# Will this change to a Trainium2 kernel pass its check?

The kernel runs 3 model parts in a row (opt, t5dec, granited) on the 8 cores of one Trainium2 chip. It is written with Tile and Bass and kept as a source tree under src/, which a build step joins into one file. The check builds it, runs it in the instruction-level simulator with the race detector on, and compares the outputs with a reference. The source before the change passes.

## The change

~~~diff
--- a/src/common/vectors.py
+++ b/src/common/vectors.py
@@ -1,10 +1,10 @@
 from src.common.consts import boot, const
 from src.common.kit import BF16, F32, G, J, P
 class ByFeature:
-    def __init__(self, kit, vectors):
-        self.kit, self.count = kit, {name: v.shape[0] for name, v in vectors.items()}
+    def __init__(self, kit, name, vectors, ring):
+        self.kit, self.name, self.count = kit, name, {name: v.shape[0] for name, v in vectors.items()}
         self.rows = J * sum(self.count.values())
-        self.raw = kit.arena.tile("row", [self.rows, 4 * P], BF16, 1)
+        self.raw = kit.arena.place(f"raw_{name}", kit.arena.plan[ring][0], [self.rows, 4 * P], BF16)
         at = 0
         for name, v in vectors.items():
             n = J * self.count[name]
@@ -16,7 +16,7 @@
         cols = self.raw[:].rearrange("n (p g) -> n g p", g=G)
         for g in range(G):
             kit.nc.tensor.transpose(ps[:, g * rows : (g + 1) * rows], cols[:, g, :], kit.ident[:rows, :rows])
-        out = const(kit, "v_features", [P, rows // J, J * G], F32)
+        out = const(kit, f"v_{self.name}", [P, rows // J, J * G], F32)
         kit.nc.vector.tensor_copy(out=out[:].rearrange("p n (j g) -> p (n j) g", g=G), in_=ps[:, : G * rows].rearrange("p (g n) -> p n g", g=G))
         at, parts = 0, {}
         for name, n in self.count.items():
--- a/src/opt/chain.py
+++ b/src/opt/chain.py
@@ -8,15 +8,17 @@
 from src.opt.config import CHUNKS, EPS, LAYERS, SCALE
 class Opt:
     def __init__(self, kit):
-        self.kit, self.xs, self.v, self.done, self.result = kit, None, None, Counter(), {}
+        self.kit, self.xs, self.v, self.done, self.result = kit, None, {}, Counter(), {}
         self.stage = Counter()
         self.hids = Permits(2)
     def own_tokens(self):
-        yield from self.kit.stream.need("optxown")
-        yield lambda: self.done[0, "projected"] > 0
+        yield from self.kit.stream.need("optown")
         self.xs = intake.own_tokens(self.kit)
     def take_vectors(self, v):
-        kit, self.v = self.kit, v
+        kit = self.kit
+        self.v |= v
+        if "b_q" not in v:
+            return
         b = const(kit, "o_bq8", [P, LAYERS, 2], F32)
         kit.nc.vector.tensor_scalar(out=b[:], in0=v["b_q"], scalar1=SCALE, scalar2=None, op0=ALU.mult)
         v["b_q"] = b
@@ -32,7 +34,6 @@
         return (yield from residual.share(self.kit, CHUNK, h, c))
     def added(self, c, l, step, bias, m, name):
         kit, tiles = self.kit, range(m.shape[1])
-        yield lambda: self.xs is not None
         new = residual.own(kit, CHUNK, 2 * c + step)
         residual.add_bias(kit, CHUNK, self.xs[c], self.v[bias][:, l, :], new)
         reads = [m, *kit.stream.tiles[name]]
@@ -42,10 +43,11 @@
     def chain(self, c):
         kit, s, done = self.kit, self.kit.stream, self.done
         for l in range(LAYERS):
-            if l:
+            if l or c:
+                yield lambda: self.xs is not None
                 h = yield from self.normed(c, l, "g_a", "b_a")
             else:
-                h = yield from intake.normed(kit, c, lambda: self.v and (self.v["g_a"][:, 0, :], self.v["b_a"][:, 0, :]))
+                h = yield from intake.normed(kit, lambda: (self.v["g_a"][:, 0, :], self.v["b_a"][:, 0, :]))
             yield lambda: l == 0 or done[l - 1, "attended"] == CHUNKS
             if c == 0:
                 self.cache = attention.Cache(kit)
--- a/src/opt/intake.py
+++ b/src/opt/intake.py
@@ -5,25 +5,19 @@
 from src.common.weave import Soon
 from src.opt.config import CHUNKS, EPS
 OWN = CHUNKS * CHUNK.n
-STAGED = [("row", 0), ("t_ck", 0), ("t_cv", 0)]
-def rows(kit, c):
-    ring, k = STAGED[c]
-    tile = kit.arena.place(f"x_rows{c}", kit.arena.plan[ring][k], [P, D], BF16)
-    src = kit.ins["opt_x"][c * P : (c + 1) * P, :]
-    kit.stream.fill(tile, [(tile[:, a : a + D // 2], src[:, a : a + D // 2]) for a in (0, D // 2)])
+WARM = 36
+def first_rows(kit):
+    tile = kit.arena.place("x_rows", kit.arena.plan["t_ck"][0], [P, D], BF16)
+    kit.stream.fill(tile, [(tile[:, a : a + D // 2], kit.ins["opt_x"][:P, a : a + D // 2]) for a in (0, D // 2)])
     return tile
 def own_rows(kit):
     raw = kit.arena.place("x_raw", kit.arena.plan["o_hid"][0], [OWN, D], BF16)
     x, pid = kit.ins["opt_x"], kit.nc.sync.partition_id()
     spans = [(0, FIRST, 0), (FIRST, CHUNK.n - FIRST, CORES * FIRST)] + [(c * CHUNK.n, CHUNK.n, c * P) for c in (1, 2)]
-    for at, own, first in spans:
-        kit.nc.sync.dma_start(out=raw[at : at + own, :], in_=x[bass.ds(pid * own + first, own), :])
+    kit.stream.fill(raw, [(raw[at : at + own, :], x[bass.ds(pid * own + first, own), :]) for at, own, first in spans])
     return raw
-def plan(kit, *names):
-    for n in names:
-        kit.stream.plan(f"optx{n}", 0, lambda n=n: own_rows(kit) if n == "own" else rows(kit, n))
 def own_tokens(kit):
-    raw, ps, out = kit.stream.get("optxown"), kit.arena.turn(), []
+    raw, ps, out = kit.stream.get("optown"), kit.arena.turn(), []
     for k, cols in enumerate(by_feature(raw[:])):
         kit.flip(ps[:, k * OWN : (k + 1) * OWN], cols)
     turned = ps[:, : 16 * OWN].rearrange("p (k c i) -> p c k i", c=CHUNKS, i=CHUNK.n)
@@ -32,20 +26,24 @@
         kit.nc.vector.tensor_copy(out=CHUNK.grid(x[:]), in_=turned[:, c])
         out.append(x)
     return out
-def normed(kit, c, gain_bias):
-    nc, out = kit.nc, kit.boxes.full(c)
-    yield from kit.stream.need(f"optx{c}")
-    x = kit.stream.get(f"optx{c}")
+def warm(kit):
+    acc = kit.arena.acc()
+    for n in range(WARM):
+        kit.nc.tensor.matmul(acc[:, :P], lhsT=kit.ident[:], rhs=kit.ident[:], start=True, stop=True)
+def normed(kit, gain_bias):
+    nc, out = kit.nc, kit.boxes.full(0)
+    yield from kit.stream.need("optx")
+    x = kit.stream.get("optx")
     norm.rows(kit, x[:], EPS)
     yield Soon(5.5)
-    yield lambda: gain_bias() is not None
+    warm(kit)
     gain, bias = gain_bias()
-    order, cols, slots = kit.ident if c else kit.order_0, by_feature(x[:]), CHUNK.slots(out)
+    cols, slots = by_feature(x[:]), CHUNK.slots(out)
     for first in range(0, len(cols), 4):
         acc, tiles = kit.arena.acc(), range(first, first + 4)
         parts = [acc[:, (k - first) * P : (k - first + 1) * P] for k in tiles]
         for k, part in zip(tiles, parts):
-            kit.mm(part, cols[k], order[:])
+            kit.mm(part, cols[k], kit.order_0[:])
         for k, part in zip(tiles, parts):
             g, b = gain[:, k : k + 1], bias[:, k : k + 1]
             if first % 8:
--- a/src/opt/weights.py
+++ b/src/opt/weights.py
@@ -1,17 +1,18 @@
 from src.common import vectors
 from src.common.kit import G, J, P
-def features(kit):
-    return {n: kit.ins["opt_" + n] for n in ("g_a", "b_a", "b_o", "g_m", "b_m", "b_down")}
+FIRST_VECTORS = ("g_a", "b_a")
+def features(kit, first):
+    return {n: kit.ins["opt_" + n] for n in (FIRST_VECTORS if first else ("b_o", "g_m", "b_m", "b_down"))}
 def biases(kit):
-    i = kit.ins
-    rows = [i["opt_" + n].rearrange("l (a p) -> (l a) p", p=P) for n in ("b_q", "b_k", "b_v")]
-    parts = [vectors.interleaved(kit, "b_up", i["opt_b_up"]), vectors.transposed(kit, "b_qkv", rows)]
-    yield [next(p) for p in parts]
-    up, cols = [next(p) for p in parts]
-    v = {"b_up": up}
-    for n, name in enumerate(("b_q", "b_k", "b_v")):
-        v[name] = cols[:, 4 * n : 4 * n + 4].rearrange("p (l a) -> p l a", a=2)
-    yield v
+    rows = [kit.ins["opt_" + n].rearrange("l (a p) -> (l a) p", p=P) for n in ("b_q", "b_k", "b_v")]
+    part = vectors.transposed(kit, "b_qkv", rows)
+    yield next(part)
+    cols = next(part)
+    yield {n: cols[:, 4 * a : 4 * a + 4].rearrange("p (l a) -> p l a", a=2) for a, n in enumerate(("b_q", "b_k", "b_v"))}
+def hidden_biases(kit):
+    part = vectors.interleaved(kit, "b_up", kit.ins["opt_b_up"])
+    yield next(part)
+    yield {"b_up": next(part)}
 def by_feature(w):
     return w.rearrange("(j p g) n -> p j (g n)", j=J, g=G)
 def square(kit, w):
--- a/src/schedule.py
+++ b/src/schedule.py
@@ -37,7 +37,7 @@
     def __init__(self, kit):
         self.kit = kit
         consts.identity(kit)
-        self.features = ByFeature(kit, opt_weights.features(kit) | t5_weights.features(kit))
+        self.features = ByFeature(kit, "first", opt_weights.features(kit, True), "n_sq")
         self.biases = opt_weights.biases(kit)
         next(self.biases)
         consts.make(kit)
@@ -46,12 +46,10 @@
         self.loads()
     def loads(self):
         kit = self.kit
-        intake.plan(kit, 0)
-        opt_weights.plan_attention(kit, 0, "vk")
-        intake.plan(kit, "own", 1)
-        opt_weights.plan_attention(kit, 0, "q")
-        intake.plan(kit, 2)
-        opt_weights.plan_attention(kit, 0, "o")
+        kit.stream.plan("optx", 0, lambda: intake.first_rows(kit))
+        opt_weights.plan_attention(kit, 0, "v")
+        kit.stream.plan("optown", 0, lambda: intake.own_rows(kit))
+        opt_weights.plan_attention(kit, 0, "kqo")
         opt_weights.plan_up(kit, 0)
         kit.stream.plan("slower", 0, kit.stream.slower)
         t5_weights.plan_source_weights(kit)
@@ -73,13 +71,19 @@
         for c in (1, 2):
             w.add(lambda c=c: CHUNKS + self.opt.stage[c], self.opt.chain(c))
         w.add(LATE, self.turn_vectors())
-        w.add(LATE, self.opt.own_tokens())
+        w.add(CHUNKS - 1, self.opt.own_tokens())
         w.add(LATE, self.outputs())
         w.run()
     def turn_vectors(self):
-        self.vectors = self.features.turn()
-        yield
-        self.opt.take_vectors(self.vectors | next(self.biases))
+        kit = self.kit
+        yield 1.9
+        self.opt.take_vectors(self.features.turn() | next(self.biases))
+        features = ByFeature(kit, "features", opt_weights.features(kit, False) | t5_weights.features(kit), "row")
+        biases = opt_weights.hidden_biases(kit)
+        next(biases)
+        yield 12.0
+        self.vectors = features.turn()
+        self.opt.take_vectors(self.vectors | next(biases))
     def prepare(self):
         kit = self.kit
         yield lambda: self.opt.done[0, "projected"] == 3
~~~

## Review

The diff edits Opt.chain in src/opt/chain.py so that chunks 1 and 2 of layer 0 take normed from own tokens instead of from staged rows. Reading the file around those hunks: what do own_tokens, take_vectors, added, normed and chain wait for, and which steps after the changed lines use self.v or self.xs?

~~~text
$ cat -n src/opt/chain.py | sed -n '1,80p'
1	from collections import Counter
2	from src.common import norm, residual
3	from src.common.consts import const
4	from src.common.groups import CHUNK
5	from src.common.kit import ALU, BF16, F32, P
6	from src.common.weave import Permits
7	from src.opt import attention, ffn, intake, weights
8	from src.opt.config import CHUNKS, EPS, LAYERS, SCALE
9	class Opt:
10	    def __init__(self, kit):
11	        self.kit, self.xs, self.v, self.done, self.result = kit, None, None, Counter(), {}
12	        self.stage = Counter()
13	        self.hids = Permits(2)
14	    def own_tokens(self):
15	        yield from self.kit.stream.need("optxown")
16	        yield lambda: self.done[0, "projected"] > 0
17	        self.xs = intake.own_tokens(self.kit)
18	    def take_vectors(self, v):
19	        kit, self.v = self.kit, v
20	        b = const(kit, "o_bq8", [P, LAYERS, 2], F32)
21	        kit.nc.vector.tensor_scalar(out=b[:], in0=v["b_q"], scalar1=SCALE, scalar2=None, op0=ALU.mult)
22	        v["b_q"] = b
23	    def passed(self, l, *names):
24	        for n in names:
25	            self.done[l, n] += 1
26	            if self.done[l, n] == CHUNKS:
27	                self.kit.stream.free(f"opt{l}{n}")
28	    def normed(self, c, l, gain, bias):
29	        h = self.kit.arena.tile("h_own", [P, CHUNK.width], BF16, c)
30	        pair = lambda: (self.v[gain][:, l, :], self.v[bias][:, l, :])
31	        yield from norm.layer_norm(self.kit, CHUNK, self.xs[c][:], pair, EPS, h[:], c)
32	        return (yield from residual.share(self.kit, CHUNK, h, c))
33	    def added(self, c, l, step, bias, m, name):
34	        kit, tiles = self.kit, range(m.shape[1])
35	        yield lambda: self.xs is not None
36	        new = residual.own(kit, CHUNK, 2 * c + step)
37	        residual.add_bias(kit, CHUNK, self.xs[c], self.v[bias][:, l, :], new)
38	        reads = [m, *kit.stream.tiles[name]]
39	        rows = yield from residual.send_sums(kit, CHUNK, [m[:, a, :] for a in tiles], kit.stream.get(name), reads, c)
40	        self.stage[c] += 1
41	        self.xs[c] = residual.fold(kit, CHUNK, rows, new, new)
42	    def chain(self, c):
43	        kit, s, done = self.kit, self.kit.stream, self.done
44	        for l in range(LAYERS):
45	            if l:
46	                h = yield from self.normed(c, l, "g_a", "b_a")
47	            else:
48	                h = yield from intake.normed(kit, c, lambda: self.v and (self.v["g_a"][:, 0, :], self.v["b_a"][:, 0, :]))
49	            yield lambda: l == 0 or done[l - 1, "attended"] == CHUNKS
50	            if c == 0:
51	                self.cache = attention.Cache(kit)
52	            names = [f"opt{l}{n}" for n in "qkv"]
53	            yield from s.need(*names)
54	            bias = {n: self.v[n][:, l, :] for n in ("b_q", "b_k", "b_v")}
55	            q = yield from attention.project(kit, h, c, [s.get(n) for n in names], bias, self.cache)
56	            done[l, "projected"] += 1
57	            self.passed(l, *"qkv")
58	            yield lambda: done[l, "projected"] > c
59	            mix = yield from attention.mix(kit, q, c, self.cache)
60	            done[l, "attended"] += 1
61	            yield from s.need(f"opt{l}o")
62	            yield from self.added(c, l, 1, "b_o", mix, f"opt{l}o")
63	            self.passed(l, "o")
64	            h = yield from self.normed(c, l, "g_m", "b_m")
65	            yield from s.need(f"opt{l}up")
66	            yield self.hids.free
67	            slot = self.hids.take()
68	            hid = yield from ffn.hidden(kit, h, s.get(f"opt{l}up"), self.v["b_up"][:, l, :], slot)
69	            self.passed(l, "up")
70	            yield from s.need(f"opt{l}down")
71	            yield from self.added(c, l, 0, "b_down", hid, f"opt{l}down")
72	            self.hids.give(slot)
73	            self.passed(l, "down")
74	        self.result[c] = self.xs[c]
~~~

Line 58 lets chunk c mix once done projected exceeds c; lines 50-51 build attention.Cache when c is 0; lines 29-32 show that normed writes h_own and calls residual.share. The diff places x_rows on plan t_ck index 0. Reading src/opt/attention.py, called at lines 51, 55 and 59: where do the Cache, project and mix tiles lie?

~~~text
$ cat -n src/opt/attention.py | sed -n '1,80p'
1	from src.common.attend import attend
2	from src.common.groups import CHUNK
3	from src.common.kit import ACT, ALU, BF16, P
4	from src.common.project import feature_major
5	from src.opt.config import COLS, SCALE
6	class Cache:
7	    def __init__(self, kit):
8	        self.k = kit.arena.tile("o_k", [P, 2, 384], BF16)
9	        self.v = kit.arena.tile("o_v", [P, 3, COLS], BF16)
10	def project(kit, h, c, w, bias, cache):
11	    nc, arena = kit.nc, kit.arena
12	    slots = CHUNK.slots(h)
13	    q = arena.tile("q", [P, 2, P], BF16, c)
14	    vt = arena.tile("o_vt", [P, 2, P], BF16, c)
15	    for name, mat in zip("vkq", (w[2], w[1], w[0])):
16	        acc = arena.acc()
17	        parts = [acc[:, a * P : (a + 1) * P] for a in range(2)]
18	        for a, part in enumerate(parts):
19	            feature_major(kit, CHUNK.tokens(part), mat, a * P, slots)
20	        for a, part in enumerate(parts):
21	            b = bias["b_" + name][:, a : a + 1]
22	            if name == "v":
23	                nc.vector.tensor_scalar(out=vt[:, a, :], in0=part, scalar1=b, scalar2=None, op0=ALU.add)
24	            else:
25	                out, scale = (q[:, a, :], SCALE) if name == "q" else (cache.k[:, a, c * P : (c + 1) * P], 1.0)
26	                nc.scalar.activation(out=out, in_=part, func=ACT.Identity, scale=scale, bias=b)
27	        yield
28	    tp = arena.turn()
29	    for a in range(2):
30	        kit.flip(tp[:, a * P : (a + 1) * P], vt[:, a, :])
31	    kit.evac(cache.v[:, c, :], tp[:, :COLS])
32	    yield 0.5
33	    return q
34	def mix(kit, q, c, cache):
35	    out = kit.arena.tile("mix", [P, 2, P], BF16, c)
36	    value = lambda j, head: cache.v[:, j, 64 * head : 64 * head + 64]
37	    yield kit.scores.free
38	    permit = kit.scores.take()
39	    yield from attend(kit, permit, q, cache.k, value, c + 1, kit.causal if c else kit.causal_0, out)
40	    kit.scores.give(permit)
41	    return out
~~~

Attention.py line 26 applies scale SCALE and then bias b_q to q, so b_q must arrive prescaled. Lines 8-9 and 13-14 name the tiles but not where they lie. Chain.py line 22 stores o_bq8 in v; after the diff self.v is another dict filled before that store. Over src/: where are SCALE, b_q, o_bq8 and self.v set or read, and does anything else put the scaled bias in?

~~~text
$ grep -rnE 'SCALE|b_q|bq8|self\.v\b|take_vectors|self\.vectors' src
src/schedule.py:80:        self.vectors = self.features.turn()
src/schedule.py:82:        self.opt.take_vectors(self.vectors | next(self.biases))
src/schedule.py:86:        self.t5 = T5(kit, self.vectors)
src/schedule.py:92:        granite = Granite(self.kit, self.vectors["granite"][:, 0, :])
src/t5dec/self_attention.py:5:from src.t5dec.config import COLS, SCALE
src/t5dec/self_attention.py:15:            kit.nc.scalar.activation(out=out, in_=part, func=ACT.Copy, scale=SCALE)
src/t5dec/config.py:2:SCALE = 0.125
src/t5dec/memory.py:8:        self.v = kit.arena.tile("t_cv", [P, CORES, COLS], BF16)
src/t5dec/memory.py:27:        kit.evac(self.v[:, b, :], acc[:, :COLS])
src/t5dec/cross_attention.py:7:from src.t5dec.config import COLS, SCALE, SOURCE
src/t5dec/cross_attention.py:16:    kit.nc.scalar.activation(out=q[:], in_=part, func=ACT.Copy, scale=SCALE)
src/opt/chain.py:8:from src.opt.config import CHUNKS, EPS, LAYERS, SCALE
src/opt/chain.py:11:        self.kit, self.xs, self.v, self.done, self.result = kit, None, None, Counter(), {}
src/opt/chain.py:18:    def take_vectors(self, v):
src/opt/chain.py:19:        kit, self.v = self.kit, v
src/opt/chain.py:20:        b = const(kit, "o_bq8", [P, LAYERS, 2], F32)
src/opt/chain.py:21:        kit.nc.vector.tensor_scalar(out=b[:], in0=v["b_q"], scalar1=SCALE, scalar2=None, op0=ALU.mult)
src/opt/chain.py:22:        v["b_q"] = b
src/opt/chain.py:30:        pair = lambda: (self.v[gain][:, l, :], self.v[bias][:, l, :])
src/opt/chain.py:37:        residual.add_bias(kit, CHUNK, self.xs[c], self.v[bias][:, l, :], new)
src/opt/chain.py:48:                h = yield from intake.normed(kit, c, lambda: self.v and (self.v["g_a"][:, 0, :], self.v["b_a"][:, 0, :]))
src/opt/chain.py:54:            bias = {n: self.v[n][:, l, :] for n in ("b_q", "b_k", "b_v")}
src/opt/chain.py:68:            hid = yield from ffn.hidden(kit, h, s.get(f"opt{l}up"), self.v["b_up"][:, l, :], slot)
src/opt/config.py:4:SCALE = 0.125
src/opt/attention.py:5:from src.opt.config import COLS, SCALE
src/opt/attention.py:9:        self.v = kit.arena.tile("o_v", [P, 3, COLS], BF16)
src/opt/attention.py:25:                out, scale = (q[:, a, :], SCALE) if name == "q" else (cache.k[:, a, c * P : (c + 1) * P], 1.0)
src/opt/weights.py:7:    rows = [i["opt_" + n].rearrange("l (a p) -> (l a) p", p=P) for n in ("b_q", "b_k", "b_v")]
src/opt/weights.py:8:    parts = [vectors.interleaved(kit, "b_up", i["opt_b_up"]), vectors.transposed(kit, "b_qkv", rows)]
src/opt/weights.py:12:    for n, name in enumerate(("b_q", "b_k", "b_v")):
src/shards.py:6:    "opt_b_q": (None, ALL),
~~~

The list shows one scaling of the bias, chain.py lines 20-22, kept as a write to v; attention.py line 26 adds the bias unscaled, so self.v after the merge holds raw b_q from weights.py. Hazard one is q with an eightfold bias (0.125 in opt/config.py line 4). In reference.py: is opt_b_q applied before scaling, is it random or zero, and what tolerance applies?

~~~text
$ grep -rnE 'b_q|0\.125|tol|random|normal|allclose|bias|b_k|zeros|scale' reference.py
4:3. Three Granite-3-style layers in a row, one new token for each of 32 sequences with a cache; scaled residual adds.
10:def _draw(key, shape, scale, shift):
11:    return (shift + scale * jax.random.normal(key, shape, jnp.float32)).astype(jnp.bfloat16)
18:    ks = jax.random.split(jax.random.key(0), 48)
19:    return {'opt_x': _draw(ks[0], (384, 2048), 1.0, 0.0), 'opt_g_a': _draw(ks[1], (2, 2048), 0.1, 1.0), 'opt_b_a': _draw(ks[2], (2, 2048), 0.1, 0.0), 'opt_w_q': _draw(ks[3], (2, 2048, 2048), 0.028726, 0.0), 'opt_b_q': _draw(ks[4], (2, 2048), 0.1, 0.0), 'opt_w_k': _draw(ks[5], (2, 2048, 2048), 0.028726, 0.0), 'opt_b_
21:def _ln(v, gain, bias, eps):
23:    return c * jax.lax.rsqrt(jnp.mean(c * c, axis=-1, keepdims=True) + eps) * gain + bias
33:def _opt(x, g_a, b_a, w_q, b_q, w_k, b_k, w_v, b_v, w_o, b_o, g_m, b_m, w_up, b_up, w_down, b_down):
34:    x, g_a, b_a, w_q, b_q, w_k, b_k, w_v, b_v, w_o, b_o, g_m, b_m, w_up, b_up, w_down, b_down = (a.astype(jnp.float32) for a in (x, g_a, b_a, w_q, b_q, w_k, b_k, w_v, b_v, w_o, b_o, g_m, b_m, w_up, b_up, w_down, b_down))
37:        q = (h @ w_q[i] + b_q[i]).reshape(384, 32, 1, 64)
38:        k = (h @ w_k[i] + b_k[i]).reshape(384, 32, 64)
40:        s = jnp.einsum('tkge,rke->kgtr', q, k) * 0.125
59:    s = jnp.einsum('tkge,rke->kgtr', q, k) * 0.125
69:    s = jnp.einsum('tkge,rke->kgtr', q, k) * 0.125
90:        s = jnp.einsum('bkge,bkse->bkgs', q, keys) * 0.125
100:def reference(opt_x, opt_g_a, opt_b_a, opt_w_q, opt_b_q, opt_w_k, opt_b_k, opt_w_v, opt_b_v, opt_w_o, opt_b_o, opt_g_m, opt_b_m, opt_w_up, opt_b_up, opt_w_down, opt_b_down, t5dec_mem, t5dec_g_a, t5dec_w_q, t5dec_w_k, t5dec_w_v, t5dec_w_o, t5dec_g_c, t5dec_w_cq, t5dec_w_ck, t5dec_w_cv, t5dec_w_co, t5dec_g_m, t5dec_w
101:    y0 = _opt(opt_x, opt_g_a, opt_b_a, opt_w_q, opt_b_q, opt_w_k, opt_b_k, opt_w_v, opt_b_v, opt_w_o, opt_b_o, opt_g_m, opt_b_m, opt_w_up, opt_b_up, opt_w_down, opt_b_down)
~~~

The diff gives the schedule numeric yields 1.9 and 12.0, gives intake.py and chain.py new needs on optx and optown, and chain.py imports Permits from src.common.weave. Reading src/common/weave.py: what does a yielded number or callable mean, and can a numeric yield resume a thread before or after another thread reads self.v entries?

~~~text
$ cat -n src/common/weave.py | sed -n '1,80p'
1	class Soon(float):
2	    pass
3	class Task:
4	    def __init__(self, gen, rank):
5	        self.gen, self.rank, self.ready, self.cond, self.soon = gen, rank, 0.0, None, False
6	    def runnable(self):
7	        return self.cond is None or self.cond()
8	class Weaver:
9	    def __init__(self, kit):
10	        self.kit, self.now, self.tasks = kit, 0.0, []
11	    def add(self, rank, gen):
12	        task = Task(gen, rank if callable(rank) else lambda: rank)
13	        task.ready = self.now
14	        self.tasks.append(task)
15	    def pick(self):
16	        able = [t for t in self.tasks if t.runnable()]
17	        assert able, f"at {self.now:.0f} us every task waits for another"
18	        self.now = max(self.now, min(t.ready for t in able))
19	        return min((t for t in able if t.ready <= self.now), key=lambda t: (not t.soon, t.rank()))
20	    def run(self):
21	        while self.tasks:
22	            task = self.pick()
23	            before = self.kit.pe
24	            try:
25	                item = next(task.gen)
26	            except StopIteration:
27	                self.tasks.remove(task)
28	                item = None
29	            self.now += self.kit.pe - before
30	            task.soon = isinstance(item, Soon)
31	            task.cond, task.ready = (item, self.now) if callable(item) else (None, self.now + (item or 0.0))
32	class Permits:
33	    def __init__(self, n):
34	        self.open = list(range(n))
35	    def free(self):
36	        return bool(self.open)
37	    def take(self):
38	        return self.open.pop(0)
39	    def give(self, k):
40	        self.open.append(k)
~~~

Weave.py lines 19-31 show that a plain numeric yield sets a ready time and leaves no condition, while a Soon also gets priority; so the yields 1.9 and 12.0 guard no key of self.v; reference.py line 19 draws b_q with deviation 0.1, and lines 37 and 40 scale the sum. Tolerance was not shown. From the diff rings n_sq, row, t_ck and o_hid: where in src/ are those rings, place and plan defined, and who else uses them?

~~~text
$ grep -rnE 'n_sq|"row"|t_ck|o_hid|x_raw|x_rows|def (place|tile|acc|turn|fill|need|plan|get|free|slower)\b|\.place\(' src
src/schedule.py:32:        kit.rows, kit.scores = Permits(len(kit.arena.plan["row"])), Permits(2)
src/common/norm.py:18:    sq = kit.arena.tile("n_sq", [P, grp.width], F32)
src/common/norm.py:24:    squares = arena.place("n_squares", arena.plan["n_sq"][0], [P, D], BF16)
src/common/arena.py:14:    def place(self, name, offset, shape, dtype):
src/common/arena.py:16:    def tile(self, ring, shape, dtype, k=None):
src/common/arena.py:20:        return self.place(f"{ring}{k}", offsets[k], shape, dtype)
src/common/arena.py:24:    def acc(self):
src/common/arena.py:28:    def turn(self):
src/common/mailbox.py:3:BOXES = [("box_rows", 4096, 3), ("box_full", 4096, 3), ("box_hidden", 2048, 1), ("box_out", 4096, 2)]
src/common/mailbox.py:7:        self.rows_tiles = [tile("box_rows", 2048) for _ in range(3)]
src/common/stream.py:14:    def plan(self, name, slots, load):
src/common/stream.py:16:    def slower(self):
src/common/stream.py:35:    def need(self, *names):
src/common/stream.py:38:    def get(self, name):
src/common/stream.py:40:    def free(self, *names):
src/common/stream.py:50:        self.tiles[self.name].append(self.kit.arena.place(f"w{k}", self.offsets[k], [P, SLOT], BF16))
src/common/stream.py:52:    def fill(self, tile, moves):
src/common/weave.py:35:    def free(self):
src/common/consts.py:12:    return arena.place(name, units[at], shape, dtype)
src/common/vectors.py:7:        self.raw = kit.arena.tile("row", [self.rows, 4 * P], BF16, 1)
src/common/vectors.py:13:    def turn(self):
src/common/collect.py:10:    rows = arena.tile("row", [grp.n, 2048], BF16, slot)
src/common/residual.py:10:    y = arena.tile("row", [grp.total, 2048], BF16, k)
src/t5dec/plan.py:2:    ("t_ck", 4096, 1),
src/t5dec/memory.py:7:        self.k = kit.arena.tile("t_ck", [P, 2, CORES * P], BF16)
src/t5dec/memory.py:9:    def turn(self, tokens, out):
src/t5dec/memory.py:37:                mem = kit.arena.tile("row", [P, KT, P], BF16, slot)
src/layout.py:10:    ("row", 4 * KB, 2),
src/layout.py:12:    ("n_sq", KB, 2),
src/layout.py:26:def plan():
src/build.py:181:    def place(name):
src/opt/intake.py:8:STAGED = [("row", 0), ("t_ck", 0), ("t_cv", 0)]
src/opt/intake.py:11:    tile = kit.arena.place(f"x_rows{c}", kit.arena.plan[ring][k], [P, D], BF16)
src/opt/intake.py:16:    raw = kit.arena.place("x_raw", kit.arena.plan["o_hid"][0], [OWN, D], BF16)
src/opt/intake.py:22:def plan(kit, *names):
src/opt/plan.py:11:    ("o_hid", 2048, 2),
src/opt/ffn.py:8:    hid = arena.tile("o_hid", [P, HT, P], BF16, slot)
src/granited/weights.py:46:def plan(kit):
src/granited/cache.py:3:def turn(kit, k_past, kt):
~~~

The rings sit in src/layout.py lines 10-12 and the plan files; norm.py line 24 puts n_squares at n_sq index 0, the place the diff gives raw_first, which the vector turn still has to read. Arena.py lines 14-20 define place and tile. Reading src/common/arena.py: what releases or orders one placed tile against another tile that overlaps its bytes?

~~~text
$ cat -n src/common/arena.py | sed -n '1,50p'
1	from concourse import bass
2	from src.common.kit import BF16, F32, P
3	BANK = 2048
4	ACC, SCORE, TURN = (0, 1, 2), (3, 5), (7,)
5	class Arena:
6	    def __init__(self, kit, stack, plan):
7	        tc = kit.tc
8	        self.sbuf = stack.enter_context(tc.tile_pool(name="arena", bufs=1))
9	        self.psum = stack.enter_context(tc.tile_pool(name="banks", bufs=1, space=bass.MemoryType.PSUM))
10	        self.plan, self.count = plan, {}
11	    def next(self, ring, slots):
12	        n = self.count[ring] = self.count.get(ring, -1) + 1
13	        return n % slots
14	    def place(self, name, offset, shape, dtype):
15	        return self.sbuf.tile(list(shape), dtype, name=name, tag=name, offset=offset)
16	    def tile(self, ring, shape, dtype, k=None):
17	        offsets = self.plan[ring]
18	        if k is None:
19	            k = self.next(ring, len(offsets))
20	        return self.place(f"{ring}{k}", offsets[k], shape, dtype)
21	    def banks(self, kind, banks, shape, dtype, k=None):
22	        k = banks[self.next(kind, len(banks)) if k is None else k]
23	        return self.psum.tile(list(shape), dtype, name=f"{kind}{k}", tag=f"{kind}{k}", offset=k * BANK)
24	    def acc(self):
25	        return self.banks("acc", ACC, [P, 512], F32)
26	    def score(self, k):
27	        return self.banks("sc", SCORE, [P, 2, 512], F32, k)
28	    def turn(self):
29	        return self.banks("tp", TURN, [P, 1024], BF16)
~~~

Arena.py lines 14-20 place tiles by offset in one pool and show no permit; what orders overlaps lies in the library, so emission order is what src decides: raw_first against n_squares at n_sq, and the later raw at row. The diff sets yields 1.9 and 12.0 in turn_vectors. Reading src/schedule.py: in which order and with which ranks do the tasks run, and what else takes row?

~~~text
$ cat -n src/schedule.py | sed -n '22,98p'
22	E = mybir.EngineType
23	BY_HAND = {E.PE, E.Activation, E.DVE, E.Pool}
24	LOADS, CRITICAL, CHUNKS, SOURCE, KEYS, LATE = 0, 1, 10, 15, 16, 20
25	def run(tc, ins, outs):
26	    kit = Kit(tc, ins, outs)
27	    with ExitStack() as stack:
28	        kit.arena = Arena(kit, stack, plan())
29	        kit.boxes = Mailboxes(kit)
30	        kit.exchange = Exchange(kit, stack, kit.boxes.all, SENDS)
31	        kit.weaver, kit.stream, kit.pipeline = Weaver(kit), Stream(kit), Pipeline(kit)
32	        kit.rows, kit.scores = Permits(len(kit.arena.plan["row"])), Permits(2)
33	        stack.enter_context(tc.manual_schedule(engines=BY_HAND))
34	        kit.nc.scalar.preload_act_table_set(TABLES)
35	        Program(kit).run()
36	class Program:
37	    def __init__(self, kit):
38	        self.kit = kit
39	        consts.identity(kit)
40	        self.features = ByFeature(kit, opt_weights.features(kit) | t5_weights.features(kit))
41	        self.biases = opt_weights.biases(kit)
42	        next(self.biases)
43	        consts.make(kit)
44	        consts.masks(kit)
45	        self.opt = Opt(kit)
46	        self.loads()
47	    def loads(self):
48	        kit = self.kit
49	        intake.plan(kit, 0)
50	        opt_weights.plan_attention(kit, 0, "vk")
51	        intake.plan(kit, "own", 1)
52	        opt_weights.plan_attention(kit, 0, "q")
53	        intake.plan(kit, 2)
54	        opt_weights.plan_attention(kit, 0, "o")
55	        opt_weights.plan_up(kit, 0)
56	        kit.stream.plan("slower", 0, kit.stream.slower)
57	        t5_weights.plan_source_weights(kit)
58	        t5_weights.plan_source(kit, 0)
59	        opt_weights.plan_down(kit, 0)
60	        opt_weights.plan_attention(kit, 1, "vkqo")
61	        t5_weights.plan_source(kit, 1)
62	        opt_weights.plan_up(kit, 1)
63	        opt_weights.plan_down(kit, 1)
64	        for q in (2, 3):
65	            t5_weights.plan_source(kit, q)
66	        t5_weights.plan_layer(kit)
67	        granite_weights.plan(kit)
68	    def run(self):
69	        kit, w = self.kit, self.kit.weaver
70	        w.add(LOADS, kit.stream.loader())
71	        w.add(CRITICAL, self.critical())
72	        w.add(SOURCE, self.prepare())
73	        for c in (1, 2):
74	            w.add(lambda c=c: CHUNKS + self.opt.stage[c], self.opt.chain(c))
75	        w.add(LATE, self.turn_vectors())
76	        w.add(LATE, self.opt.own_tokens())
77	        w.add(LATE, self.outputs())
78	        w.run()
79	    def turn_vectors(self):
80	        self.vectors = self.features.turn()
81	        yield
82	        self.opt.take_vectors(self.vectors | next(self.biases))
83	    def prepare(self):
84	        kit = self.kit
85	        yield lambda: self.opt.done[0, "projected"] == 3
86	        self.t5 = T5(kit, self.vectors)
87	        kit.weaver.add(LATE, self.late_constants())
88	        yield
89	        yield from self.t5.mem.task()
90	    def late_constants(self):
91	        yield 60.0
92	        granite = Granite(self.kit, self.vectors["granite"][:, 0, :])
93	        yield 20.0
94	        granite.make()
95	        self.granite = granite
96	        self.kit.weaver.add(KEYS, self.granite.keys())
97	    def critical(self):
98	        kit, opt = self.kit, self.opt
~~~

Schedule.py lines 70-78 show chains 1 and 2 at rank 10 plus stage and turn_vectors at LATE 20; the earlier grep lists users of row in vectors.py, collect.py, residual.py and t5dec/memory.py, but how they use the permits of line 32 was not followed. The diff turns x_raw loads from nc.sync.dma_start into stream.fill with a sync partition_id. Reading src/common/stream.py: which queue does fill use, and does need or get cover optown?

~~~text
$ cat -n src/common/stream.py | sed -n '1,70p'
1	import math
2	from src.common.kit import BF16, P
3	SLOT = 4096
4	PARTS = 4
5	class Stream:
6	    def __init__(self, kit):
7	        self.kit = kit
8	        self.offsets = kit.arena.plan["w"]
9	        self.open, self.held, self.views, self.tiles, self.due = list(range(len(self.offsets))), {}, {}, {}, {}
10	        self.lanes = [kit.tc.alloc_semaphore(f"lane{n}") for n in range(3)]
11	        self.loads, self.clock, self.queue = 0, 0.0, []
12	        self.run, self.pace = 512, 3.6
13	        self.stores, self.finished = [], False
14	    def plan(self, name, slots, load):
15	        self.queue.append((name, slots, load))
16	    def slower(self):
17	        self.lanes, self.run, self.pace = self.lanes[:2], 256, 4.8
18	    def loader(self):
19	        while self.queue:
20	            name, slots, load = self.queue.pop(0)
21	            if slots:
22	                yield lambda: len(self.open) >= slots
23	            self.name, self.tiles[name] = name, []
24	            self.views[name] = load()
25	            self.due[name] = self.clock
26	            yield
27	        self.finished = True
28	        for out, box in self.stores:
29	            self.kit.nc.sync.dma_start(out=out, in_=box)
30	    def store(self, out, box):
31	        if self.finished:
32	            self.kit.nc.sync.dma_start(out=out, in_=box)
33	        else:
34	            self.stores.append((out, box))
35	    def need(self, *names):
36	        yield lambda: all(n in self.views for n in names)
37	        yield max(0.0, max(self.due[n] for n in names) - self.kit.weaver.now)
38	    def get(self, name):
39	        return self.views[name]
40	    def free(self, *names):
41	        for n in names:
42	            self.open += self.held.pop(n)
43	            del self.views[n]
44	    def extend(self, offsets):
45	        self.open += range(len(self.offsets), len(self.offsets) + len(offsets))
46	        self.offsets = self.offsets + offsets
47	    def slot(self):
48	        k = self.open.pop(0)
49	        self.held.setdefault(self.name, []).append(k)
50	        self.tiles[self.name].append(self.kit.arena.place(f"w{k}", self.offsets[k], [P, SLOT], BF16))
51	        return self.tiles[self.name][-1]
52	    def fill(self, tile, moves):
53	        sync = self.kit.nc.sync
54	        lane = self.lanes[self.loads % len(self.lanes)]
55	        self.loads += 1
56	        size = sum(math.prod(src.shape) for _, src in moves) / (P * SLOT)
57	        self.clock = max(self.clock, self.kit.weaver.now) + self.pace * size
58	        with self.kit.tc.tile_critical(name=f"load{self.loads}", done={(lane, 16 * len(moves)): [tile]}):
59	            for out, src in moves:
60	                sync.dma_start(out=out, in_=src).then_inc(lane, 16)
61	    def flat(self, src):
62	        n, tile = src.shape[1], self.slot()
63	        ways = max(1, min(4, n // self.run))
64	        runs = [t.rearrange("p (r n) -> p r n", n=n if ways == 1 else self.run) for t in (tile[:, :n], src)]
65	        self.fill(tile, [[r[:, a::ways, :] for r in runs] for a in range(ways)])
66	        return tile[:, :n]
67	    def blocks(self, src):
68	        _, a, n = src.shape
69	        tile = self.slot()
70	        view = tile[:, : a * n].rearrange("p (a n) -> p a n", n=n)
~~~

Stream.py lines 52-60 show fill issuing on nc.sync, the queue of the old x_raw load and partition_id; need at lines 35-37 covers optown. By line 57, 2 x 128 x 1024 / (128 x 4096) x 3.6 makes optx due at 1.8, before the vector turn at 1.9. Reading src/common/norm.py: does norm.rows write n_squares over raw_first, and from which engine?

~~~text
$ cat -n src/common/norm.py | sed -n '1,45p'
1	from src.common.kit import ACT, ALU, BF16, D, F32, P, X
2	from src.common.weave import Soon
3	def means(kit, grp, parts, k):
4	    nc, arena, n = kit.nc, kit.arena, grp.n
5	    part = arena.tile("n_part", [P, len(parts) * n], F32, k)
6	    for a, t in enumerate(parts):
7	        nc.vector.tensor_reduce(out=part[:, a * n : (a + 1) * n], in_=t.rearrange("p (k i) -> p i k", i=n), axis=X, op=ALU.add)
8	    yield Soon(2.5)
9	    ps = arena.acc()
10	    kit.mm(ps[:, : len(parts) * n], kit.mean[:], part[:])
11	    return ps[:, : len(parts) * n]
12	def inv_root(kit, var, eps):
13	    t = kit.arena.tile("n_stat", [P, var.shape[1]], F32)
14	    kit.nc.scalar.activation(out=t[:], in_=var, func=ACT.Ln, bias=kit.eps[eps][: var.shape[0], :])
15	    kit.nc.scalar.activation(out=t[:], in_=t[:], func=ACT.Exp, scale=-0.5)
16	    return t[:]
17	def square(kit, grp, x):
18	    sq = kit.arena.tile("n_sq", [P, grp.width], F32)
19	    kit.nc.scalar.activation(out=sq[:], in_=x, func=ACT.Square)
20	    return sq[:]
21	def rows(kit, x, eps):
22	    nc, arena = kit.nc, kit.arena
23	    st = arena.tile("n_stat", [P, 4], F32)
24	    squares = arena.place("n_squares", arena.plan["n_sq"][0], [P, D], BF16)
25	    nc.scalar.activation(out=squares[:], in_=x, func=ACT.Square, accum_out=st[:, 1:2])
26	    nc.vector.tensor_reduce(out=st[:, 0:1], in_=x, axis=X, op=ALU.add)
27	    nc.vector.tensor_scalar(out=st[:, :2], in0=st[:, :2], scalar1=1.0 / D, scalar2=None, op0=ALU.mult)
28	    mean = st[:, 0:1]
29	    nc.vector.tensor_tensor(out=st[:, 2:3], in0=mean, in1=mean, op=ALU.mult)
30	    nc.vector.tensor_tensor(out=st[:, 2:3], in0=st[:, 1:2], in1=st[:, 2:3], op=ALU.subtract)
31	    nc.vector.tensor_scalar(out=st[:, 2:3], in0=st[:, 2:3], scalar1=0.0, scalar2=None, op0=ALU.max)
32	    rstd = inv_root(kit, st[:, 2:3], eps)
33	    nc.vector.tensor_scalar(out=st[:, 3:4], in0=mean, scalar1=rstd, scalar2=-1.0, op0=ALU.mult, op1=ALU.mult)
34	    most = 1280
35	    nc.vector.tensor_scalar(out=x[:, :most], in0=x[:, :most], scalar1=mean, scalar2=rstd, op0=ALU.subtract, op1=ALU.mult)
36	    nc.scalar.activation(out=x[:, most:], in_=x[:, most:], func=ACT.Identity, scale=rstd, bias=st[:, 3:4])
37	def layer_norm(kit, grp, x, gain_bias, eps, out, k):
38	    nc, arena, n = kit.nc, kit.arena, grp.n
39	    ps = yield from means(kit, grp, [x, square(kit, grp, x)], k)
40	    gain, bias = gain_bias()
41	    st = arena.tile("n_stat", [P, 2 * n], F32)
42	    nc.vector.tensor_copy(out=st[:], in_=ps)
43	    var = arena.tile("n_stat", [P, n], F32)
44	    nc.vector.tensor_tensor(out=var[:], in0=st[:, :n], in1=st[:, :n], op=ALU.mult)
45	    nc.vector.tensor_tensor(out=var[:], in0=st[:, n:], in1=var[:], op=ALU.subtract)
~~~

Norm.py lines 24-25 answer yes: the scalar engine writes n_squares at n_sq index 0, over raw_first, and by weave.py lines 15-19 that step at 1.8 likely precedes the turn at 1.9. Over docs/: how does Tile order a tile placed by offset over an earlier one still to be read, by release, last use or allocation?

~~~text
$ grep -rnE 'overlap|explicit offset|offset=|last use|stale|released|same bytes|same tag' docs
(library or docs, not printed)
~~~

The docs listing gave no answer in its lines but pointed to docs/trainium-docs/programming-models/02-tile.md, lines 29 and 36, on tiles at an offset and reuse waits. Reading there, as the n_squares write over raw_first depends on it: does a later tile wait for the last access of the earlier one, and is a read emitted after it refused?

~~~text
$ cat -n docs/trainium-docs/programming-models/02-tile.md | sed -n '29,108p'
(library or docs, not printed)
~~~

The page 02-tile.md, lines 46-50, says of tiles placed with offset= that Tile holds back the first write of one until the tiles written before it on those bytes are finished with; these lines do not state that a read emitted later is refused. The n_squares hazard is then likely a wait; row and tolerance stay open. Does the run show wrong values from the unscaled b_q?

## Verdict

1. The change splits the vectors into two loads, moves x_raw into stream.fill, gives chunks 1 and 2 the own-token path, and makes self.v a dict merged by take_vectors.
2. Before, chain.py line 19 made self.v and v one dict, so line 22 put o_bq8 (b_q times SCALE) in the dict that line 54 reads.
3. Now self.v |= v copies the raw b_q first, and the kept line v["b_q"] = b alters only the argument. Line 54 passes raw b_q. Attention.py lines 25-26 compute SCALE times the product plus bias. SCALE is 0.125 (opt/config.py line 4), so the bias in q is eight times too large. Reference.py lines 37 and 40 scale the whole sum, and line 19 draws b_q with deviation 0.1, so the scores change.
4. raw_first and n_squares share n_sq index 0 (norm.py line 24). Tile's page orders the first write after the last use of the earlier tile; likely safe.
5. x_raw: fill issues on nc.sync (stream.py lines 53-60) as before; need covers optown. Lane counts against later loads were not traced to the end; open.
6. raw_features on row index 0 against residual rows, t_ck against the T5 cache, and the dropped xs wait in added were not followed to the end; open. The tolerance was not read.
7. The unscaled bias weighs most: no fault of order, likely a comparison failure.

Forecast: wrong values.

## The check

~~~text
tile_stack_opt_t5dec_granited.py: 44 modules, 1741 lines
Relative error of output 0 in the simulator: 3.975e-01
Relative error of output 1 in the simulator: 4.608e-01
Relative error of output 2 in the simulator: 4.504e-01
E   AssertionError: relative error 3.975047e-01 > 2e-2 in output 0
E   assert 0.3975046700572181 < 0.02
1 failed
~~~

## Finding the cause

The run answers yes to wrong values: relative errors 0.398, 0.461 and 0.450 against 0.02, with no race or bad read, though three outputs fail. Whether b_q explains outputs 1 and 2 was not shown. Reading reference.py from line 33: do the second and third outputs depend on the first, and how does b_q enter?

~~~text
$ cat -n reference.py | sed -n '33,105p'
33	def _opt(x, g_a, b_a, w_q, b_q, w_k, b_k, w_v, b_v, w_o, b_o, g_m, b_m, w_up, b_up, w_down, b_down):
34	    x, g_a, b_a, w_q, b_q, w_k, b_k, w_v, b_v, w_o, b_o, g_m, b_m, w_up, b_up, w_down, b_down = (a.astype(jnp.float32) for a in (x, g_a, b_a, w_q, b_q, w_k, b_k, w_v, b_v, w_o, b_o, g_m, b_m, w_up, b_up, w_down, b_down))
35	    for i in range(2):
36	        h = _ln(x, g_a[i], b_a[i], 1e-05)
37	        q = (h @ w_q[i] + b_q[i]).reshape(384, 32, 1, 64)
38	        k = (h @ w_k[i] + b_k[i]).reshape(384, 32, 64)
39	        val = (h @ w_v[i] + b_v[i]).reshape(384, 32, 64)
40	        s = jnp.einsum('tkge,rke->kgtr', q, k) * 0.125
41	        gap = jnp.arange(384)[:, None] - jnp.arange(384)[None, :]
42	        s = jnp.where(gap >= 0, s, -jnp.inf)
43	        mix = jnp.einsum('kgtr,rke->tkge', jax.nn.softmax(s, axis=-1), val).reshape(384, 2048)
44	        y = mix @ w_o[i] + b_o[i]
45	        x = x + y
46	        h = _ln(x, g_m[i], b_m[i], 1e-05)
47	        pre = h @ w_up[i] + b_up[i]
48	        hid = jnp.maximum(pre, 0.0)
49	        y = hid @ w_down[i] + b_down[i]
50	        x = x + y
51	    return x.astype(jnp.bfloat16)
52	
53	def _t5dec(x, mem, g_a, w_q, w_k, w_v, w_o, g_c, w_cq, w_ck, w_cv, w_co, g_m, w_gate, w_up, w_down):
54	    x, mem, g_a, w_q, w_k, w_v, w_o, g_c, w_cq, w_ck, w_cv, w_co, g_m, w_gate, w_up, w_down = (a.astype(jnp.float32) for a in (x, mem, g_a, w_q, w_k, w_v, w_o, g_c, w_cq, w_ck, w_cv, w_co, g_m, w_gate, w_up, w_down))
55	    h = _rms(x, g_a, 1e-06)
56	    q = (h @ w_q).reshape(128, 32, 1, 64)
57	    k = (h @ w_k).reshape(128, 32, 64)
58	    val = (h @ w_v).reshape(128, 32, 64)
59	    s = jnp.einsum('tkge,rke->kgtr', q, k) * 0.125
60	    gap = jnp.arange(128)[:, None] - jnp.arange(128)[None, :]
61	    s = jnp.where(gap >= 0, s, -jnp.inf)
62	    mix = jnp.einsum('kgtr,rke->tkge', jax.nn.softmax(s, axis=-1), val).reshape(128, 2048)
63	    y = mix @ w_o
64	    x = x + y
65	    h = _rms(x, g_c, 1e-06)
66	    q = (h @ w_cq).reshape(128, 32, 1, 64)
67	    k = (mem @ w_ck).reshape(1024, 32, 64)
68	    val = (mem @ w_cv).reshape(1024, 32, 64)
69	    s = jnp.einsum('tkge,rke->kgtr', q, k) * 0.125
70	    mix = jnp.einsum('kgtr,rke->tkge', jax.nn.softmax(s, axis=-1), val).reshape(128, 2048)
71	    y = mix @ w_co
72	    x = x + y
73	    h = _rms(x, g_m, 1e-06)
74	    hid = jax.nn.gelu(h @ w_gate, approximate=True) * (h @ w_up)
75	    y = hid @ w_down
76	    x = x + y
77	    return x.astype(jnp.bfloat16)
78	
79	def _granited(x, g_a, w_q, w_k, w_v, k_past, v_past, w_o, g_m, w_gate, w_up, w_down, cos, sin):
80	    x, g_a, w_q, w_k, w_v, k_past, v_past, w_o, g_m, w_gate, w_up, w_down, cos, sin = (a.astype(jnp.float32) for a in (x, g_a, w_q, w_k, w_v, k_past, v_past, w_o, g_m, w_gate, w_up, w_down, cos, sin))
81	    for i in range(3):
82	        h = _rms(x, g_a[i], 1e-05)
83	        q = (h @ w_q[i]).reshape(32, 8, 4, 64)
84	        k = (h @ w_k[i]).reshape(32, 8, 64)
85	        val = (h @ w_v[i]).reshape(32, 8, 64)
86	        q = _turn_granited(q, cos[:, None, None, :], sin[:, None, None, :])
87	        k = _turn_granited(k, cos[:, None, :], sin[:, None, :])
88	        keys = jnp.concatenate([k_past[i], k[:, :, None, :]], axis=2)
89	        vals = jnp.concatenate([v_past[i], val[:, :, None, :]], axis=2)
90	        s = jnp.einsum('bkge,bkse->bkgs', q, keys) * 0.125
91	        mix = jnp.einsum('bkgs,bkse->bkge', jax.nn.softmax(s, axis=-1), vals).reshape(32, 2048)
92	        y = mix @ w_o[i]
93	        x = x + 0.5 * y
94	        h = _rms(x, g_m[i], 1e-05)
95	        hid = jax.nn.silu(h @ w_gate[i]) * (h @ w_up[i])
96	        y = hid @ w_down[i]
97	        x = x + 0.5 * y
98	    return x.astype(jnp.bfloat16)
99	
100	def reference(opt_x, opt_g_a, opt_b_a, opt_w_q, opt_b_q, opt_w_k, opt_b_k, opt_w_v, opt_b_v, opt_w_o, opt_b_o, opt_g_m, opt_b_m, opt_w_up, opt_b_up, opt_w_down, opt_b_down, t5dec_mem, t5dec_g_a, t5dec_w_q, t5dec_w_k, t5dec_w_v, t5dec_w_o, t5dec_g_c, t5dec_w_cq, t5dec_w_ck, t5dec_w_cv, t5dec_w_co, t5dec_g_m, t5dec_w_gate, t5dec_w_up, t5dec_w_down, granited_g_a, granited_w_q, granited_w_k, granited_w_v, granited_k_past, granited_v_past, granited_w_o, granited_g_m, granited_w_gate, granited_w_up, granited_w_down, granited_cos, granited_sin):
101	    y0 = _opt(opt_x, opt_g_a, opt_b_a, opt_w_q, opt_b_q, opt_w_k, opt_b_k, opt_w_v, opt_b_v, opt_w_o, opt_b_o, opt_g_m, opt_b_m, opt_w_up, opt_b_up, opt_w_down, opt_b_down)
102	    y1 = _t5dec(y0[:128, :2048], t5dec_mem, t5dec_g_a, t5dec_w_q, t5dec_w_k, t5dec_w_v, t5dec_w_o, t5dec_g_c, t5dec_w_cq, t5dec_w_ck, t5dec_w_cv, t5dec_w_co, t5dec_g_m, t5dec_w_gate, t5dec_w_up, t5dec_w_down)
103	    y2 = _granited(y1[:32, :2048], granited_g_a, granited_w_q, granited_w_k, granited_w_v, granited_k_past, granited_v_past, granited_w_o, granited_g_m, granited_w_gate, granited_w_up, granited_w_down, granited_cos, granited_sin)
104	    return (y0, y1, y2)
~~~

Reference.py lines 101-103 answer yes: y0 feeds y1 and y1 feeds y2, and b_q enters at line 37 before the scale of line 40, so one wrong q can spoil the three outputs. Does storing the scaled bias in self.v bring the errors under 0.02?

The message names a relative error of 0.398 in output 0, above 0.02. In Opt.take_vectors the old code bound self.v to the argument, so v["b_q"] = b also replaced the entry that chain reads. The change's line self.v |= v copies the entries into a separate dict made in __init__, before the kept line v["b_q"] = b, which now changes the argument alone. The line bias = {n: self.v[n][:, l, :] ...} in chain then hands raw b_q to attention.project, where the scalar engine computes 0.125 times the product plus bias. The bias in q is eight times too large in both layers, which changes the attention scores. Reference.py lines 101-103 pass y0 on to y1 and y1 on to y2, so outputs 1 and 2 fail too.

~~~diff
--- a/src/opt/chain.py
+++ b/src/opt/chain.py
@@ -21,7 +21,7 @@
             return
         b = const(kit, "o_bq8", [P, LAYERS, 2], F32)
         kit.nc.vector.tensor_scalar(out=b[:], in0=v["b_q"], scalar1=SCALE, scalar2=None, op0=ALU.mult)
-        v["b_q"] = b
+        self.v["b_q"] = b
     def passed(self, l, *names):
         for n in names:
             self.done[l, n] += 1
~~~

The kernel likely passes with the three relative errors below 0.02, since q then receives the scaled bias o_bq8 and the order of instructions stays nearly the same. If an error near 0.4 stays in output 0, another operand of the first layer is wrong as well.

~~~text
tile_stack_opt_t5dec_granited.py: 44 modules, 1741 lines
Relative error of output 0 in the simulator: 5.028e-03
Relative error of output 1 in the simulator: 6.655e-03
Relative error of output 2 in the simulator: 7.549e-03
1 passed
~~~

## Why

In src/opt/chain.py, the changed take_vectors merges its argument into a separate dict with self.v |= v, but keeps v["b_q"] = b, so the scaled tile o_bq8 reaches the argument alone and chain reads raw b_q from self.v. In src/opt/attention.py, project scales the product by 0.125 and then adds that bias, which is eight times too large. The changed kernel failed with relative error 0.398 in output 0; outputs 1 and 2, which reference.py derives from it in turn, showed 0.461 and 0.450. Replacing v["b_q"] = b by self.v["b_q"] = b brought the errors to 0.0050, 0.0067 and 0.0075, and the check passed. In these runs, the comparison passed where the scaled bias stood in the dict that chain reads, and failed where it stood only in another.

Read before the verdict: src/opt/chain.py:1-80, src/opt/attention.py:1-80, src/common/weave.py:1-80, src/common/arena.py:1-50, src/schedule.py:22-98, src/common/stream.py:1-70, src/common/norm.py:1-45, docs/trainium-docs/programming-models/02-tile.md:29-108.
